# Will this change to a Trainium2 kernel pass its check?

The kernel runs 3 model parts in a row (gemma1b, dsv2, olmo1) on the 8 cores of one Trainium2 chip. It is written with Tile and Bass and kept as a source tree under src/, which a build step joins into one file. The check builds it, runs it in the instruction-level simulator with the race detector on, and compares the outputs with a reference. The source before the change passes.

## The change

~~~diff
--- a/src/dsv2/mlp.py
+++ b/src/dsv2/mlp.py
@@ -17,11 +17,11 @@
     sb, (c0, n), size = k.sb, GROUPS[g], HIDDEN[j][1]
     for w, bank, out in (("d_gate", banks[0], sb["d_a"]), ("d_up", banks[1], sb[f"d_hid{g}"])):
         t = _product(k, g, j, w, bank)
-        k.dve.wait(t, k.m["r2", half(g)[0]], k.m.get("d_a free"), k.m["d_zeros"])
+        k.dve.wait(t, k.m["r2", half(g)[0]], k.m.get("d_a free") if j == 0 else None, k.m["d_zeros"])
         k.m["d_ab", g] = k.banks.free[bank] = tt(k.dve, out[0:size, j, 0:n], k.banks.acc(bank, size, n), sb["r2"][0:size, c0 : c0 + n], ALU.mult)
-def act(k, g):
+def act(k, g, j0=0, j1=6):
     sb, n, size = k.sb, GROUPS[g][1], HIDDEN[-1][1]
-    parts = ((slice(0, 128), slice(0, 5)), (slice(0, size), slice(5, 6)))
+    parts = [(slice(0, 128), slice(j0, min(j1, 5)))] * (j0 < 5) + [(slice(0, size), slice(5, 6))] * (j1 == 6)
     k.act.wait(k.m["d_ab", g])
     for rows, tiles in parts:
         s = activate(k, sb["d_a"][rows, tiles, 0:n], sb["d_a"][rows, tiles, 0:n], ACT.Silu)
--- a/src/dsv2/out.py
+++ b/src/dsv2/out.py
@@ -33,7 +33,7 @@
     a = k.banks.free[bank] = copy(k.dve, sb["xg_src"].bitcast(F32)[:, g, 128:129], k.banks.acc(bank, 128, 1))
     before = [k.m["y0b", 2]] if g else []
     k.m["xg", g] = k.exchange.gather(sb[f"xg{g}"].bitcast(I32)[:], sb["xg_src"].bitcast(I32)[:, g, :], "R p c -> S p R c", after=[a, k.m["xg_src", g], *before])
-def token_scales(k, g, bank):
+def start_scales(k, g):
     sb = k.sb
     total, scale = sb.tiny(f"x2_total{g}", [128, 1], F32), sb.tiny(f"x2_scale{g}", [128, 1], F32)
     k.dve.wait(k.m["xg", g])
@@ -42,8 +42,10 @@
     k.dve.wait(a)
     a = ts(k.dve, total[:], total[:], 1.0 / 2048, ALU.mult, EPS, ALU.add)
     k.pool.wait(a, k.pool.last)
-    a = tt(k.pool, scale[:], total[:], sb["minus_half"][:], ALU.pow)
-    k.pe.wait(a, k.m["ident_f"], k.banks.free[bank])
+    k.m["x2_scale", g] = tt(k.pool, scale[:], total[:], sb["minus_half"][:], ALU.pow)
+def end_scales(k, g, bank):
+    sb, scale = k.sb, k.sb[f"x2_scale{g}"]
+    k.pe.wait(k.m["x2_scale", g], k.m["ident_f"], k.banks.free[bank])
     t = mm(k, k.banks.acc(bank, 128, 128), scale[:].to_broadcast([128, 128]), sb["ident_f"][:], True, True, mark=True)
     k.dve.wait(t)
     k.m["r2", g] = k.banks.free[bank] = copy(k.dve, sb["r2"][:, _cols(g)], k.banks.acc(bank, 128, 128))
--- a/src/phases/dsv2.py
+++ b/src/phases/dsv2.py
@@ -45,6 +45,7 @@
     attend.mix(k, 0, 0, 6)
     attend.mix(k, 0, 1, 7)
     finish.rows(k, 0, (4, 5))
+    warm(k, 6, 2)
     lift_half(k, 1, (4, 5, 0, 1))
     k.m["kT free"] = k.m["up done", 2]
     for chunk, free in ((0, k.m["query", 1, 1]), (1, k.m["query", 1, 1]), (2, [k.m["kn", 1, 1], k.m["d_v", 1]])):
--- a/src/phases/last.py
+++ b/src/phases/last.py
@@ -1,4 +1,5 @@
 from src.common import act_tables
+from src.common.warm import warm
 from src.dsv2 import mlp, out, rows
 from src.gemma1b import finish
 from src.olmo1 import attend, inputs, project
@@ -16,7 +17,9 @@
         for n in quads:
             mlp.down(k, g, n // 2, n % 2, banks[n], n % 2 == 1)
     act_tables.use(k, "silu")
-    out.token_scales(k, 0, 5)
+    out.start_scales(k, 0)
+    warm(k, 8, 0)
+    out.end_scales(k, 0, 5)
     for j in range(6):
         up(0, j)
     mlp.act(k, 0)
@@ -27,21 +30,22 @@
     up(1, 1)
     turn_keys(k, (4, 5), 8, 9)
     up(1, 2)
+    up(1, 3)
     mlp.finish(k, 0, 6)
     project.send(k)
     finish.rows(k, 2, (4, 5))
-    up(1, 3)
     turn_keys(k, (6, 7), 10, 11)
+    out.start_scales(k, 1)
     for part in (0, 1):
         inputs.load_values(k, part, k.m["keys read", part + 4])
     inputs.load_wo(k, k.m["y1b", 0])
     up(1, 4)
     up(1, 5)
-    out.token_scales(k, 1, 4)
+    out.end_scales(k, 1, 4)
     mlp.act(k, 1)
     act_tables.use(k, "exp")
+    project.center(k, 4)
     up(2, 0)
-    project.center(k, 4)
     down(1, 0, 1)
     for i in range(3):
         project.project(k, i, 5)
@@ -50,11 +54,10 @@
     inputs.load_values(k, 4, k.m["rows", "y0_2"].read)
     inputs.load_values(k, 5, k.m["d_y", 1].read)
     project.rotate(k, 4, 5)
-    up(2, 1)
+    up(2, 1), up(2, 2)
     attend.scores(k, 0, 96, 4)
-    up(2, 2)
+    up(2, 3)
     attend.turn_scores(k, 4, 5, 6)
-    up(2, 3)
     attend.softmax(k, 5, 6)
     mlp.finish(k, 1, 7)
     for name in ("y0_0", "y0_1", "y0_2"):
@@ -64,14 +67,16 @@
     attend.turn_probs(k, 5, 6)
     attend.mix(k, 0, 96, 4)
     k.finished.output(k.pool, "y1_0")
+    act_tables.use(k, "silu")
+    mlp.act(k, 2, 0, 5)
     up(2, 5)
-    act_tables.use(k, "silu")
-    mlp.act(k, 2)
+    mlp.act(k, 2, 5, 6)
     down(2, 0, 1)
     o_out.w_o(k, 4)
     down(2, 2)
     o_out.rows(k, 5)
     down(2, 3)
+    warm(k, 12, 7)
     mlp.finish(k, 2, 6)
     k.pool.wait(k.exchange.all_read)
     rows.rows(k, 1, 5)
~~~

## Review

The diff changes the waits and the Silu split in src/dsv2/mlp.py: the wait on "d_a free" now holds for j == 0 alone, and act takes j0 and j1. This look is to find out where "d_a free" is set, what act signals, and what k.m["d_ab", g] records when act reads part of d_a.

~~~text
$ cat -n src/dsv2/mlp.py | sed -n '1,70p'
1	from src.common.kit import ACT, ALU
2	from src.common.ops import act_copy, activate, copy, mm, tt
3	from src.dsv2.config import FF, GROUPS, HIDDEN, half
4	def _product(k, g, j, w, bank):
5	    (_, n), (h, c0), h0 = GROUPS[g], half(g), HIDDEN[j][0]
6	    k.pe.wait(k.m["d_pad"], k.m[w], k.m["xg", h], k.banks.free[bank])
7	    for kt in range(16):
8	        t = mm(k, k.banks.acc(bank, 128, n), k.sb[w][:, FF * kt + h0 : FF * kt + h0 + 128], k.sb[f"xg{h}"][:, kt // 2, 128 * (kt % 2) + c0 : 128 * (kt % 2) + c0 + n],
9	               kt == 0, kt == 15, mark=kt == 15)
10	    return t
11	def zero_rows(k):
12	    for g in range(3):
13	        for rows in (slice(32, 64), slice(64, 128)):
14	            k.pool.wait(k.pool.last)
15	            k.m["d_zeros"] = k.pool.done(k.nc.gpsimd.memset(k.sb[f"d_hid{g}"][rows, 5, :], 0.0))
16	def up_tile(k, g, j, banks):
17	    sb, (c0, n), size = k.sb, GROUPS[g], HIDDEN[j][1]
18	    for w, bank, out in (("d_gate", banks[0], sb["d_a"]), ("d_up", banks[1], sb[f"d_hid{g}"])):
19	        t = _product(k, g, j, w, bank)
20	        k.dve.wait(t, k.m["r2", half(g)[0]], k.m.get("d_a free"), k.m["d_zeros"])
21	        k.m["d_ab", g] = k.banks.free[bank] = tt(k.dve, out[0:size, j, 0:n], k.banks.acc(bank, size, n), sb["r2"][0:size, c0 : c0 + n], ALU.mult)
22	def act(k, g):
23	    sb, n, size = k.sb, GROUPS[g][1], HIDDEN[-1][1]
24	    parts = ((slice(0, 128), slice(0, 5)), (slice(0, size), slice(5, 6)))
25	    k.act.wait(k.m["d_ab", g])
26	    for rows, tiles in parts:
27	        s = activate(k, sb["d_a"][rows, tiles, 0:n], sb["d_a"][rows, tiles, 0:n], ACT.Silu)
28	    k.dve.wait(s)
29	    for rows, tiles in parts:
30	        hid = sb[f"d_hid{g}"][rows, tiles, :]
31	        k.m["d_hid", g] = k.m["d_a free"] = tt(k.dve, hid, sb["d_a"][rows, tiles, 0:n], hid, ALU.mult)
32	def down(k, g, i, quad, bank, on_act):
33	    sb, n, src = k.sb, GROUPS[g][1], k.sb[f"d_y_src{g}"]
34	    y = k.banks.acc(bank, 128, 4 * n).rearrange("p (s t) -> p s t", s=4)
35	    k.pe.wait(k.m["d_down"], k.m["d_hid", g], k.banks.free[bank])
36	    for s in range(4):
37	        m = 2 * (4 * quad + s) + i
38	        for j in range(6):
39	            t = mm(k, y[:, s, :], sb["d_down"][:, j, 128 * m : 128 * m + 128], sb[f"d_hid{g}"][:, j, :], j == 0, j == 5, mark=j == 5)
40	    lane = k.act if on_act else k.dve
41	    lane.wait(t)
42	    out = src[:, 4 * quad : 4 * quad + 4, i, :]
43	    e = k.banks.free[bank] = act_copy(k, out, y) if on_act else copy(k.dve, out, y)
44	    k.m["d_y part", g, i, quad] = e
45	    if i and quad:
46	        parts = [k.m["d_y part", g, a, b] for a in (0, 1) for b in (0, 1)]
47	        k.m["d_y", g] = k.exchange.scatter(sb[f"d_y_dst{g}"][:], src[:], "R p S i t -> S p R i t", after=parts)
48	def finish(k, g, bank):
49	    sb, (c0, n) = k.sb, GROUPS[g]
50	    y = k.banks.acc(bank, 128, 2 * n)
51	    k.pe.wait(k.m["d_y", g], k.banks.free[bank])
52	    for r in range(8):
53	        t = mm(k, y, k.c["ident"], sb[f"d_y_dst{g}"][:, r, :, :], r == 0, r == 7, mark=r == 7)
54	    k.dve.wait(t)
55	    cols, y = slice(c0, c0 + n), y.rearrange("p (i t) -> p i t", i=2)
56	    k.m["y1b", g] = k.banks.free[bank] = tt(k.dve, sb["y1b"][:, :, cols], y, sb["x2"][:, :, cols], ALU.add)
~~~

The lines show k.m["d_a free"] set at line 31 of src/dsv2/mlp.py by the DVE multiply, and k.m["d_ab", g] overwritten by each product's multiply at line 21. The diff reorders steps in src/phases/last.py. This look asks which banks the down steps take and what order the steps had before the change.

~~~text
$ cat -n src/phases/last.py | sed -n '1,80p'
1	from src.common import act_tables
2	from src.dsv2 import mlp, out, rows
3	from src.gemma1b import finish
4	from src.olmo1 import attend, inputs, project
5	from src.olmo1 import out as o_out
6	from src.phases.keys import turn_keys
7	from src.phases.mlp import UP
8	def stream_for_olmo1(k):
9	    for i in range(3):
10	        for k0 in (0, 8):
11	            inputs.load_projection(k, i, k0, k0 + 8, ())
12	    inputs.load_values(k, 2, k.m["keys read", 2])
13	def dsv2_mlp_and_olmo1(k):
14	    up = lambda g, j: mlp.up_tile(k, g, j, UP[j % 2])
15	    def down(g, *quads, banks=(0, 1, 2, 3)):
16	        for n in quads:
17	            mlp.down(k, g, n // 2, n % 2, banks[n], n % 2 == 1)
18	    act_tables.use(k, "silu")
19	    out.token_scales(k, 0, 5)
20	    for j in range(6):
21	        up(0, j)
22	    mlp.act(k, 0)
23	    up(1, 0)
24	    down(0, 0, 1, 2, 3, banks=(4, 5, 6, 7))
25	    turn_keys(k, (4, 5), 6, 7)
26	    inputs.load_values(k, 3, k.m["keys read", 3])
27	    up(1, 1)
28	    turn_keys(k, (4, 5), 8, 9)
29	    up(1, 2)
30	    mlp.finish(k, 0, 6)
31	    project.send(k)
32	    finish.rows(k, 2, (4, 5))
33	    up(1, 3)
34	    turn_keys(k, (6, 7), 10, 11)
35	    for part in (0, 1):
36	        inputs.load_values(k, part, k.m["keys read", part + 4])
37	    inputs.load_wo(k, k.m["y1b", 0])
38	    up(1, 4)
39	    up(1, 5)
40	    out.token_scales(k, 1, 4)
41	    mlp.act(k, 1)
42	    act_tables.use(k, "exp")
43	    up(2, 0)
44	    project.center(k, 4)
45	    down(1, 0, 1)
46	    for i in range(3):
47	        project.project(k, i, 5)
48	    project.token_scales(k, 4)
49	    down(1, 2, 3)
50	    inputs.load_values(k, 4, k.m["rows", "y0_2"].read)
51	    inputs.load_values(k, 5, k.m["d_y", 1].read)
52	    project.rotate(k, 4, 5)
53	    up(2, 1)
54	    attend.scores(k, 0, 96, 4)
55	    up(2, 2)
56	    attend.turn_scores(k, 4, 5, 6)
57	    up(2, 3)
58	    attend.softmax(k, 5, 6)
59	    mlp.finish(k, 1, 7)
60	    for name in ("y0_0", "y0_1", "y0_2"):
61	        k.finished.output(k.sp, name)
62	    up(2, 4)
63	    rows.rows(k, 0, 7)
64	    attend.turn_probs(k, 5, 6)
65	    attend.mix(k, 0, 96, 4)
66	    k.finished.output(k.pool, "y1_0")
67	    up(2, 5)
68	    act_tables.use(k, "silu")
69	    mlp.act(k, 2)
70	    down(2, 0, 1)
71	    o_out.w_o(k, 4)
72	    down(2, 2)
73	    o_out.rows(k, 5)
74	    down(2, 3)
75	    mlp.finish(k, 2, 6)
76	    k.pool.wait(k.exchange.all_read)
77	    rows.rows(k, 1, 5)
~~~

The lines show the former order: up(2, 5) before the switch to silu and act(2), and banks 4 to 7 given to the first down steps. The diff adds warm calls on banks 0, 2 and 7. This look asks where warm is defined and which calls to it the source already holds.

~~~text
$ grep -rnE 'warm|UP =|token_scales\(|"x2_scale|minus_half' src
src/olmo1/project.py:29:def token_scales(k, bank):
src/gemma1b/turn_x.py:31:def token_scales(k):
src/phases/last.py:19:    out.token_scales(k, 0, 5)
src/phases/last.py:40:    out.token_scales(k, 1, 4)
src/phases/last.py:48:    project.token_scales(k, 4)
src/phases/mlp.py:5:UP = ((0, 2), (1, 3))
src/phases/attention.py:2:from src.common.warm import warm
src/phases/attention.py:23:    warm(k, 12, 7)
src/phases/attention.py:35:    turn_x.token_scales(k)
src/phases/attention.py:70:    warm(k, 8, 5)
src/phases/attention.py:75:        warm(k, 4, 5)
src/phases/dsv2.py:1:from src.common.warm import warm
src/phases/dsv2.py:63:    warm(k, 3, 0)
src/phases/dsv2.py:70:    warm(k, 3, 0)
src/common/warm.py:2:def warm(k, n, bank):
src/common/consts.py:43:    nc.gpsimd.memset(sb.tiny("minus_half", [128, 1], F32)[:], -0.5)
src/dsv2/out.py:36:def token_scales(k, g, bank):
src/dsv2/out.py:38:    total, scale = sb.tiny(f"x2_total{g}", [128, 1], F32), sb.tiny(f"x2_scale{g}", [128, 1], F32)
src/dsv2/out.py:45:    a = tt(k.pool, scale[:], total[:], sb["minus_half"][:], ALU.pow)
~~~

The grep gives warm at src/common/warm.py:2, and UP at src/phases/mlp.py:5 as banks (0, 2) for even j and (1, 3) for odd j. Bank 7 and bank 0 were each warmed elsewhere. This look asks what warm writes, what it waits on, and whether it records a release of the bank.

~~~text
$ cat -n src/common/warm.py | sed -n '1,20p'
1	from src.common.ops import mm
2	def warm(k, n, bank):
3	    k.pe.wait(k.m["ones"], k.banks.free[bank])
4	    ones = k.sb["ones"][:]
5	    for _ in range(n):
6	        t = mm(k, k.banks.acc(bank, 128, 512), ones, ones.unsqueeze(1).to_broadcast([128, 4, 128]), True, True, mark=_ == n - 1)
7	    k.banks.free[bank] = t
~~~

The grep names the warm call sites src/phases/dsv2.py:63 and 70, and the diff puts warm(k, 6, 2) after the rows step in that file. This look asks which steps hold bank 2 before and after that place, and which ran just before the new warm.

~~~text
$ cat -n src/phases/dsv2.py | sed -n '1,80p'
1	from src.common.warm import warm
2	from src.dsv2 import attend, inputs, lift, mlp, out, project
3	from src.gemma1b import finish
4	from src.olmo1 import inputs as o_inputs
5	from src.olmo1 import project as o_project
6	from src.phases.keys import turn_keys
7	from src.phases.mlp import gemma1b_down
8	def queries(k, g, banks):
9	    for part, bank in zip((2, 0, 1), banks):
10	        project.query_tile(k, g, part, bank)
11	    project.rotate_queries(k, g, banks[0])
12	def lift_half(k, g, banks):
13	    a, b, c, d = banks
14	    lift.latent_squares(k, g)
15	    lift.keys(k, g, 0, a)
16	    lift.keys(k, g, 1, b)
17	    lift.latent_scales(k, g, c)
18	    lift.values(k, g, d)
19	    lift.scale_keys(k, g, 0, a)
20	    lift.scale_keys(k, g, 1, b)
21	def stream_for_mlp(k, part):
22	    if part == 0:
23	        for k0 in (4, 8):
24	            inputs.load_up(k, "gate", k0, k0 + 4, k.m["y", 0])
25	    elif part == 1:
26	        for name, k0 in (("gate", 12), ("up", 0), ("up", 4), ("up", 8), ("up", 12)):
27	            inputs.load_up(k, name, k0, k0 + 4, k.m["kvT", 0])
28	    else:
29	        inputs.load_down(k, range(6), k.m["xg", 0])
30	def dsv2_attention(k):
31	    project.latents(k, 0, 4)
32	    project.rotate_keys(k, 0, 3)
33	    queries(k, 0, (5, 6, 7))
34	    gemma1b_down(k, 2)
35	    stream_for_mlp(k, 1)
36	    lift_half(k, 0, (4, 5, 2, 3))
37	    attend.scores(k, 0, 0, 6)
38	    attend.scores(k, 0, 1, 7)
39	    attend.softmax(k, 0, (6, 7))
40	    project.latents(k, 1, 4)
41	    project.rotate_keys(k, 1, 3)
42	    queries(k, 1, (5, 0, 1))
43	    attend.turn_probs(k, 0, 0, 2)
44	    attend.turn_probs(k, 0, 1, 3)
45	    attend.mix(k, 0, 0, 6)
46	    attend.mix(k, 0, 1, 7)
47	    finish.rows(k, 0, (4, 5))
48	    lift_half(k, 1, (4, 5, 0, 1))
49	    k.m["kT free"] = k.m["up done", 2]
50	    for chunk, free in ((0, k.m["query", 1, 1]), (1, k.m["query", 1, 1]), (2, [k.m["kn", 1, 1], k.m["d_v", 1]])):
51	        o_inputs.load_keys(k, chunk, free)
52	    attend.scores(k, 1, 0, 4)
53	    attend.scores(k, 1, 1, 5)
54	    attend.softmax(k, 1, (4, 5))
55	    finish.start(k, 2, 0)
56	    finish.end(k, 2, 1)
57	    attend.turn_probs(k, 1, 0, 2)
58	    attend.turn_probs(k, 1, 1, 3)
59	    attend.mix(k, 1, 0, 6)
60	    attend.mix(k, 1, 1, 7)
61	    out.w_o(k, 0, 4)
62	    out.residual(k, 0, 4)
63	    warm(k, 3, 0)
64	    out.send(k, 0, 2)
65	    turn_keys(k, (0, 1), 0, 1, 2)
66	    out.w_o(k, 1, 5)
67	    stream_for_mlp(k, 2)
68	    o_inputs.load_keys(k, 3, k.m["d_out", 1])
69	    out.residual(k, 1, 5)
70	    warm(k, 3, 0)
71	    out.send(k, 1, 2)
72	    turn_keys(k, (6, 7), 3, 4, 5)
73	    for chunk in (4, 5):
74	        o_inputs.load_keys(k, chunk, k.m["keys read", chunk - 4])
75	    finish.rows(k, 1, (2, 3))
76	    o_project.prepare(k)
77	    mlp.zero_rows(k)
~~~

The look at warm shows that it waits on k.banks.free[bank] and then stores its own matmul mark there, and dsv2.py places bank 2 under turn_probs at line 43 before the new warm. This look, following k.banks in those lines, asks what free and acc are.

~~~text
$ cat -n src/common/banks.py | sed -n '1,30p'
1	from concourse import mybir
2	class Banks:
3	    def __init__(self, nc):
4	        self.f32 = [nc.alloc_psum_tensor(f"bank{b}", [128, 512], mybir.dt.float32) for b in range(8)]
5	        self.bf16 = [t.bitcast(mybir.dt.bfloat16) for t in self.f32]
6	        self.free = [None] * 8
7	    def acc(self, b, n, cols, first=0):
8	        return self.f32[b][0:n, first : first + cols]
9	    def turn(self, b, n, cols, first=0):
10	        return self.bf16[b][0:n, first : first + cols]
~~~

The look at dsv2.py shows the d_zeros step at line 77 and no placement of d_a. The tile d_a loses its wait for j above 0, so this look asks where d_a, d_hid and r2 are placed and named over the source, and who else shares those bytes.

~~~text
$ grep -rnE 'd_a\b|d_hid|"ones"|"r2"|GROUPS|def half|def wait|def tiny|def done|def mm|def place|banks\.free\[' src
src/olmo1/project.py:19:    k.m["o_c"] = k.banks.free[bank] = tt(k.dve, sb["o_c"][:], y, over_tiles(mean, 16), ALU.subtract)
src/olmo1/project.py:25:    k.pe.wait(k.m["o_cg"], k.m["o_w", i], k.banks.free[bank] if i == 0 else None)
src/olmo1/project.py:34:    k.m["o_scale"] = k.banks.free[bank] = rsqrt(k, scale[:], scale[:], var, 1.0, sb["eps"][:])
src/olmo1/project.py:40:    k.m["o_vT"] = k.banks.free[qkv_bank] = tt(dve, sb["o_vT"][:].rearrange("p (h b) -> p h b", h=2), qkv[:, 4:6, :], over_tiles(sb["o_scale"][:], 2), ALU.mult)
src/olmo1/project.py:41:    k.pe.wait(a, k.m["o_rot"], k.banks.free[bank])
src/olmo1/project.py:47:    k.m["o_qxk"] = k.banks.free[bank] = tt(dve, sb["o_qxk"][:], sb["o_q"][:], rot[:, 96:192], ALU.mult)
src/olmo1/plan.py:2:def place(k):
src/olmo1/attend.py:5:    k.pe.wait(k.m["o_q"], k.m["o_kT"], k.banks.free[bank] if first == 0 else None)
src/olmo1/attend.py:11:    a = k.banks.free[s_bank] = copy(k.dve, sb["o_s"][:], k.banks.acc(s_bank, 128, PAIRS))
src/olmo1/attend.py:12:    k.pe.wait(k.m["o_qxk"], k.m["ones_f"], k.banks.free[new_bank])
src/olmo1/attend.py:14:    k.pe.wait(a, k.m["ident_f"], k.banks.free[bank])
src/olmo1/attend.py:29:    k.banks.free[bank] = k.banks.free[new_bank] = a
src/olmo1/attend.py:39:    k.pe.wait(k.m["o_p"], k.banks.free[bank])
src/olmo1/attend.py:42:    k.m["o_pT"] = k.banks.free[bank] = copy(k.dve, sb["o_pT"][:], k.banks.turn(bank, 128, PAIRS))
src/olmo1/attend.py:43:    k.pe.wait(k.m["o_w_new"], k.banks.free[new_bank])
src/olmo1/attend.py:47:    k.m["o_new v"] = k.banks.free[new_bank] = tt(k.dve, sb["o_qxk"][:], sb["o_vT"][:], w, ALU.mult)
src/olmo1/attend.py:50:    k.pe.wait(k.m["o_pT"], k.m["o_v"], k.banks.free[bank] if first == 0 else None)
src/olmo1/attend.py:56:        a = k.banks.free[bank] = tt(k.dve, sb["o_q"][:], out, sb["o_qxk"][:], ALU.add)
src/olmo1/out.py:5:    k.pe.wait(k.m["o_mix"], k.m["o_wo"], k.banks.free[bank])
src/olmo1/out.py:11:    k.m["y2b"] = k.banks.free[bank] = tt(k.dve, y2[:], out, sb["y1b"][:, :, 0:48], ALU.add)
src/olmo1/out.py:14:    k.pe.wait(k.m["y2b"], k.banks.free[bank])
src/olmo1/out.py:18:    a = k.banks.free[bank] = copy(k.dve, tok[:], k.banks.turn(bank, 48, 256))
src/olmo1/keys.py:5:    k.pe.wait(k.m["keys", chunk], k.banks.free[bank])
src/olmo1/keys.py:13:    e = k.banks.free[bank] = act_copy(k, out, src) if on_act else copy(k.dve, out, src)
src/gemma1b/config.py:9:GROUPS, EACH = 3, 16
src/gemma1b/inputs.py:5:from src.gemma1b.config import FF, GROUPS, HIDDEN, KT, PAD, WINDOW
src/gemma1b/inputs.py:21:    k.m["x48"] = [k.stream.load(x48[16 * g : 16 * g + 16, :], x[bass.ds(k.sp_pid * 16 + 128 * g, 16), :]) for g in range(GROUPS)]
src/gemma1b/tables.py:4:    k.pe.wait(k.m["g_n"], k.m["ones"], k.banks.free[bank])
src/gemma1b/tables.py:5:    k.m["head gains"] = mm(k, k.banks.acc(bank, 128, 512), k.sb["ones"][0:1, :], k.sb["head_gains"][0:1, :], True, True, mark=True)
src/gemma1b/tables.py:18:    k.banks.free[bank] = k.m["table", what]
src/gemma1b/mlp.py:7:        pe.wait(k.m["hT", g], k.m[w], k.m["pad"], k.banks.free[bank])
src/gemma1b/mlp.py:13:            a = k.banks.free[bank] = activate(k, sb["act1"][0:size, slot, :], k.banks.acc(bank, size, 128), ACT.Gelu_apprx_tanh)
src/gemma1b/mlp.py:16:    k.banks.free[banks[1]] = k.m["act1 free", slot] = k.m["hid", g, j] = e
src/gemma1b/mlp.py:20:        k.pe.wait(k.m["hT", g], k.banks.free[bank])
src/gemma1b/mlp.py:25:        k.m["late", g] = k.banks.free[bank] = copy(k.dve, out[0:size, j, :], k.banks.acc(bank, size, 128))
src/gemma1b/mlp.py:42:    pe.wait(k.m["w_down"], k.banks.free[bank])
src/gemma1b/mlp.py:51:    e = k.banks.free[bank] = act_copy(k, out, y) if on_act else copy(k.dve, out, y)
src/gemma1b/mlp.py:58:    k.pe.wait(k.m["y", g], k.banks.free[bank])
src/gemma1b/turn_x.py:8:    k.pe.wait(k.m["consts"], k.banks.free[b])
src/gemma1b/turn_x.py:16:    k.banks.free[b] = e
(139 lines in all)
~~~

The file banks.py shows free as one mark per bank with None at the start, and acc adds no guard of its own. The grep was cut at 40 of 139 lines, and those 40 did not show d_a placed; they name a place function in src/olmo1/plan.py, so src/dsv2 likely has its plan. This look asks where d_a, d_hid and r2 lie and what shares their bytes.

~~~text
$ cat -n src/dsv2/plan.py | sed -n '1,70p'
1	from src.common.kit import BF, F32
2	from src.dsv2.config import FF, GROUPS, PAD
3	def place(k):
4	    row = k.sb.row
5	    row("C", 0, ("d_wq", [128, 9, 384], BF), ("d_wkv", [128, 9, 192], BF), ("d_lift", [128, 4, 512], BF), ("d_wo", [128, 16, 256], BF),
6	        ("d_down", [128, 6, 2048], BF))
7	    row("C", 27264, ("d_wq_raw", [128, 16, 384], BF), ("d_wkv_raw", [128, 16, 192], BF))
8	    row("A", 0, ("d_gate", [128, 16 * FF + PAD], BF), ("d_up", [128, 16 * FF + PAD], BF))
9	    at = row("D", 43712, *((f"yr{h}", [128, 8, 11, 16], BF) for h in (0, 1)),
10	             *((f"kvT{h}", [128, 512], BF) for h in (0, 1)), *((f"kv_src{h}", [128, 64], BF) for h in (0, 1)),
11	             *((f"k_raw{h}", [128, 128], BF) for h in (0, 1)))
12	    at = row("D", at, ("qn", [128, 2, 256], BF), ("q_raw", [128, 256], BF), ("q_rot", [128, 256], BF), ("d_t1", [128, 128], F32),
13	        ("d_t2", [128, 128], F32), ("d_cosT", [128, 256], BF), ("d_sinT", [128, 256], BF), ("d_mix_src", [128, 2, 128], BF),
14	        ("k_rot", [128, 256], BF), ("kn", [128, 2, 256], BF), ("fold", [128, 384], F32))
15	    assert k.sb.at["fold"] == 58304 and at <= 60096
16	    row("D", 60096, ("x2", [128, 2, 256], F32))
17	    row("D", 0, ("lat_sq0", [128, 4, 128], BF), ("lat_r0", [128, 128], F32), ("d_prob0", [128, 2, 128], F32), ("d_probn0", [128, 2, 128], BF),
18	        ("d_probT0", [128, 2, 128], BF), ("d_v", [128, 2, 256], BF), ("d_mix0", [128, 8, 2, 128], BF))
19	    row("D", 8704, ("lat_sq1", [128, 4, 128], BF), ("lat_r1", [128, 128], F32), ("d_probn1", [128, 2, 256], BF), ("d_probT1", [128, 2, 256], BF))
20	    row("D", 13312, ("d_mix1", [128, 8, 2, 128], BF))
21	    row("D", 17408, ("xg1", [128, 8, 258], BF), ("d_prob1", [128, 2, 256], F32))
22	    row("D", 27136, ("xg0", [128, 8, 258], BF), ("xg_src", [128, 2, 258], BF))
23	    row("D", 12288, ("x2_sq", [128, 2, 256], BF))
24	    row("D", 0, ("r2", [128, 256], F32), ("d_a", [128, 6, 128], BF))
25	    row("D", 3584, ("y1_tok", [128, 2, 256], BF), *((f"d_hid{g}", [128, 6, n], BF) for g, (_, n) in enumerate(GROUPS)), ("y1b", [128, 2, 256], BF))
26	    row("D", 8704, *((f"d_y_src{g}", [128, 8, 2, n], BF) for g, (_, n) in enumerate(GROUPS)))
27	    for g, place_ in enumerate((58560, 43712, 32768)):
28	        row("D", place_, (f"d_y_dst{g}", [128, 8, 2, GROUPS[g][1]], BF))
~~~

The plan puts r2 at D 0 and d_a behind it, with y1_tok and d_hid from D 3584, so d_a (1024 + 1536 = 2560) ends below them. Open hazards: bank 2 under warm(k, 6, 2), bank 7 under warm(k, 12, 7), the life of ones, DVE order at d_a, an early DVE block on xg1. This look, from dsv2.py lines 43 to 46, asks whether turn_probs frees bank 2 only after its copy.

~~~text
$ cat -n src/dsv2/attend.py | sed -n '1,70p'
1	from src.common.ops import act_copy, copy, mm, turn
2	from src.common.softmax import row_softmax
3	from src.dsv2.config import SCALE
4	def scores(k, g, h, bank):
5	    sb, rot, keys, q = k.sb, slice(64 * h, 64 * h + 64), 128 * (g + 1), slice(128 * g, 128 * g + 128)
6	    k.pe.wait([(k.m["kn", i, h], k.m["k_rot", i]) for i in range(g + 1)], k.m["query", g, h], k.m["q_rot", g], k.banks.free[bank])
7	    s = k.banks.acc(bank, 128, keys)
8	    mm(k, s, sb["qn"][:, h, q], sb["kn"][:, h, 0:keys], True, False)
9	    mm(k, s, sb["q_rot"][rot, q], sb["k_rot"][rot, 0:keys], False, False)
10	    t = mm(k, s[:, keys - 128 : keys], k.c["ident"], k.c["tri"], False, True, mark=True)
11	    k.m["d_scores", g, h] = (s, t, sb[f"d_prob{g}"][:, h, :], sb[f"d_probn{g}"][:, h, :])
12	def softmax(k, g, banks):
13	    k.act.wait(k.m["y", 2].read if g else None)
14	    done, reads = row_softmax(k, f"d{g}", [k.m["d_scores", g, 0], k.m["d_scores", g, 1]], SCALE)
15	    for h in (0, 1):
16	        k.m["d_prob", g, h], k.banks.free[banks[h]] = done[h], reads[h]
17	def turn_probs(k, g, h, bank):
18	    sb = k.sb
19	    k.pe.wait(k.m["d_prob", g, h], k.banks.free[bank])
20	    for b in range(g + 1):
21	        t = turn(k, k.banks.turn(bank, 128, 128, 128 * b), sb[f"d_probn{g}"][:, h, 128 * b : 128 * b + 128], k.c["ident"], mark=b == g)
22	    k.dve.wait(t)
23	    k.m["d_probT", g, h] = k.banks.free[bank] = copy(k.dve, sb[f"d_probT{g}"][:, h, :], k.banks.turn(bank, 128, 128 * (g + 1)))
24	def mix(k, g, h, bank):
25	    sb, out = k.sb, k.banks.acc(bank, 128, 128)
26	    k.pe.wait(k.m["d_probT", g, h], [k.m["d_v", i] for i in range(g + 1)], k.banks.free[bank])
27	    for b in range(g + 1):
28	        t = mm(k, out, sb["d_v"][:, b, 128 * h : 128 * h + 128], sb[f"d_probT{g}"][:, h, 128 * b : 128 * b + 128], b == 0, b == g, mark=b == g)
29	    k.act.wait(t, k.m["d_mix", 0].read if g else None)
30	    e = k.banks.free[bank] = act_copy(k, sb["d_mix_src"][:, h, :], out)
31	    if h:
32	        k.m["d_mix", g] = k.exchange.gather(sb[f"d_mix{g}"][:], sb["d_mix_src"][:], "R p h t -> S p R h t", after=[e, k.m["y0b", 2] if g else None])
~~~

The plan left open who frees bank 7 and where ones lives. By the diff and the listing of last.py, warm(k, 12, 7) follows rows.rows(k, 0, 7) and finish(k, 1, 7). This look asks what rows does with its bank, where the ones tile is placed and written, and where tiny and wait are defined.

~~~text
$ grep -rnE '"ones"|def (tiny|row|wait|done|rows|alloc|place|__getitem__)\b|banks\.(acc|turn|free).*bank.*tok|at\[name\]|"y0b"' src
src/olmo1/plan.py:2:def place(k):
src/olmo1/out.py:12:def rows(k, bank):
src/olmo1/out.py:18:    a = k.banks.free[bank] = copy(k.dve, tok[:], k.banks.turn(bank, 48, 256))
src/gemma1b/tables.py:4:    k.pe.wait(k.m["g_n"], k.m["ones"], k.banks.free[bank])
src/gemma1b/tables.py:5:    k.m["head gains"] = mm(k, k.banks.acc(bank, 128, 512), k.sb["ones"][0:1, :], k.sb["head_gains"][0:1, :], True, True, mark=True)
src/gemma1b/plan.py:4:def place(k):
src/gemma1b/finish.py:16:    k.m["y0b", g] = k.m["norm free", g % 2] = tt(k.dve, y, sb[f"yg{g % 2}"][:], sb["x1"][:, :, own(g)], ALU.add)
src/gemma1b/finish.py:18:        k.m["y0 sq", g] = squares(k, y, k.m["y0b", g], sb[f"nsq{g % 2}"][:])
src/gemma1b/finish.py:21:    ones = [sb["twos"][:] if kt < 7 else sb["ones"][:] for kt in range(KT)]
src/gemma1b/finish.py:26:                                      "R p f -> S p R f", after=[a, k.m["y0b", g]])
src/gemma1b/finish.py:27:def rows(k, g, banks):
src/gemma1b/finish.py:29:    k.pe.wait(k.m["y0b", g])
src/common/finished.py:13:    def done(self):
src/common/warm.py:3:    k.pe.wait(k.m["ones"], k.banks.free[bank])
src/common/warm.py:4:    ones = k.sb["ones"][:]
src/common/arena.py:17:        self.at[name] = at
src/common/arena.py:20:    def tiny(self, name, shape, dtype):
src/common/arena.py:27:    def row(self, zone, at, *items):
src/common/arena.py:35:    def __getitem__(self, name):
src/common/lanes.py:9:    def done(self, inst):
src/common/lanes.py:14:    def wait(self, *marks):
src/common/consts.py:41:    for name, value in (("ones", 1.0), ("twos", 2.0), ("over512", 2.0**-9), ("over2048", 2.0**-11)):
src/common/norms.py:20:    sums, t = column_sums(k, bank, pieces, ones or k.sb["ones"][:], [ready, k.m["ones"]])
src/dsv2/rows.py:2:def rows(k, tile, bank):
src/dsv2/rows.py:8:    e = k.banks.free[bank] = copy(k.dve, sb["y1_tok"][:, tile, :], k.banks.turn(bank, 128, 256))
src/dsv2/plan.py:3:def place(k):
src/dsv2/attend.py:32:        k.m["d_mix", g] = k.exchange.gather(sb[f"d_mix{g}"][:], sb["d_mix_src"][:], "R p h t -> S p R h t", after=[e, k.m["y0b", 2] if g else None])
src/dsv2/out.py:29:    k.pe.wait(k.m["x2_sq", g], k.m["ones"], k.banks.free[bank])
src/dsv2/out.py:31:        t = mm(k, k.banks.acc(bank, 128, 1), sb["x2_sq"][:, m, _cols(g)], sb["ones"][:, 0:1], m == 0, m == 1, mark=m == 1)
src/dsv2/out.py:34:    before = [k.m["y0b", 2]] if g else []
src/build.py:181:    def place(name):
~~~

Line 23 of attend.py gives turn_probs' bank to the DVE copy's mark, and src/dsv2/rows.py:8 does the same for bank 7. The grep also names wait at src/common/lanes.py:14. This look asks whether a DVE wait at j == 0 stands in the engine's order ahead of the later multiplies, and how marks count.

~~~text
$ cat -n src/common/lanes.py | sed -n '1,60p'
1	class Mark:
2	    def __init__(self, sem, value):
3	        self.sem, self.value = sem, value
4	class Lane:
5	    def __init__(self, tc, eng, name):
6	        self.eng, self.name = eng, name
7	        self.sem = tc.alloc_semaphore(f"lane_{name}")
8	        self.count, self.seen = 0, {}
9	    def done(self, inst):
10	        inst.then_inc(self.sem, 1)
11	        self.count += 1
12	        self.last = Mark(self.sem, self.count)
13	        return self.last
14	    def wait(self, *marks):
15	        want = {}
16	        for m in flat(marks):
17	            if m.value > max(want.get(id(m.sem), (0,))[0], self.seen.get(id(m.sem), 0)):
18	                want[id(m.sem)] = (m.value, m.sem)
19	        for key, (value, sem) in want.items():
20	            self.eng.wait_ge(sem, value)
21	            self.seen[key] = value
22	def flat(marks):
23	    for m in marks:
24	        if m is None:
25	            continue
26	        if isinstance(m, (list, tuple)):
27	            yield from flat(m)
28	        else:
29	            yield m
~~~

The same grep names tiny and __getitem__ at src/common/arena.py:20 and 35, and ones among the constants at src/common/consts.py:41. This look asks whether tiny tiles keep their bytes to the end, and whether k.sb["x2_scale0"] in end_scales finds the tile that start_scales made.

~~~text
$ cat -n src/common/arena.py | sed -n '1,50p'
1	from concourse import mybir
2	BASE = 16512
3	ZONES = {"CONST": (0, 8192), "A": (8192, 46080), "B": (54272, 49152), "C": (103424, 47232), "D": (150656, 62176)}
4	SIZE = {mybir.dt.bfloat16: 2, mybir.dt.float32: 4}
5	class Arena:
6	    def __init__(self, nc):
7	        self.nc, self.tensors, self.tiny_at = nc, {}, ZONES["CONST"][0]
8	        self.at = {}
9	        self.used = set()
10	        nc.alloc_sbuf_tensor("arena", [128, sum(size for _, size in ZONES.values()) // 2], mybir.dt.bfloat16)
11	    def put(self, name, shape, dtype, zone, at):
12	        size = SIZE[dtype]
13	        for n in shape[1:]:
14	            size *= n
15	        start, room = ZONES[zone]
16	        assert at % 32 == 0 and at + size <= room, (name, zone, at, size, room)
17	        self.at[name] = at
18	        self.tensors[name] = self.nc.alloc_sbuf_tensor_at(name, list(shape), dtype, offset=BASE + start + at)
19	        return self.tensors[name]
20	    def tiny(self, name, shape, dtype):
21	        size = SIZE[dtype]
22	        for n in shape[1:]:
23	            size *= n
24	        at, self.tiny_at = self.tiny_at, self.tiny_at + (size + 31) // 32 * 32
25	        self.used.add(name)
26	        return self.put(name, shape, dtype, "CONST", at)
27	    def row(self, zone, at, *items):
28	        for name, shape, dtype in items:
29	            size = SIZE[dtype]
30	            for n in shape[1:]:
31	                size *= n
32	            self.put(name, shape, dtype, zone, at)
33	            at += (size + 31) // 32 * 32
34	        return at
35	    def __getitem__(self, name):
36	        self.used.add(name)
37	        return self.tensors[name]
~~~

Lines 14 to 21 of src/common/lanes.py issue a wait on the engine at once and skip values already seen; arena.py never reuses tiny bytes, since tiny_at only grows, and looks tiles up by name. Left unread: the bodies of the olmo1 steps and of the exchange, where the moved center and the earlier wait on xg1 stay open. Question to the check: does the changed kernel pass?

## Verdict

1. The "d_a free" wait falls away for j > 0. mlp.py:20 issues it at j == 0, and lanes.py:14-21 puts it on DVE ahead of the later multiplies and skips a repeated value. Only up(2, 5) would have met a new mark, from act(2, 0, 5). It writes slice 5 of d_a and d_hid2, while that act touches slices 0 to 4. Closed.
2. Split act: the first part waits on up(2, 4), the second on up(2, 5), through k.m["d_ab", 2]. down waits on the last DVE mark of the second. Closed.
3. Warm banks: warm.py:3-7 waits on the bank's free mark and sets a new one. Bank 2 was released by the copy at attend.py:23 and bank 7 by rows.py:8. Bank 0 went next to up(0, 0), which waits on the same mark at mlp.py:6. Closed for the lines read.
4. Split scales: PE waits on x2_scale by its mark; arena.py:20-37 keeps the tile by name in bytes of its own. Closed.
5. plan.py:24-25: r2 and d_a end at D 2560, below 3584. Closed.
6. Open: DVE now blocks earlier on xg1, whose gather was issued before this phase with its sources; a cycle is unlikely. The bodies behind project.center, which moves ahead of up(2, 0), were not read; a lost order there weighs most, but its bank 4 is released by the copy in end_scales. The likely outcome is a pass.

Forecast: passes.

## The check

~~~text
tile_stack_gemma1b_dsv2_olmo1.py: 47 modules, 1617 lines
Relative error of output 0 in the simulator: 4.993e-03
Relative error of output 1 in the simulator: 6.619e-03
Relative error of output 2 in the simulator: 7.562e-03
1 passed
~~~

## What the pass rests on

The check answered that the changed kernel passes. The split act rests on the wait on k.m["d_ab", g], which the call act(2, 5, 6) meets after up(2, 5). Since mlp.py imports activate from src.common.ops, this look asks where activate is defined and what it calls, and whether a wait on ACT stands there as well.

~~~text
$ grep -rnE 'def (activate|act_copy|tt|mm)|wait|done\(' src/common/ops.py
2:def mm(k, out, lhsT, rhs, start, stop, mark=False):
4:    return k.pe.done(inst) if mark else None
7:    return k.pe.done(inst) if mark else None
8:def activate(k, out, in_, func, scale=1.0, bias=None, accum=None):
10:    return k.act.done(k.nc.scalar.activation(out, in_, func, scale=scale, accum_out=accum, **kw))
11:def act_copy(k, out, in_, scale=1.0):
13:def tt(lane, out, a, b, op):
14:    return lane.done(lane.eng.tensor_tensor(out=out, in0=a, in1=b, op=op))
17:        return lane.done(lane.eng.tensor_scalar(out=out, in0=a, scalar1=s1, scalar2=None, op0=op0))
18:    return lane.done(lane.eng.tensor_scalar(out=out, in0=a, scalar1=s1, scalar2=s2, op0=op0, op1=op1))
20:    return lane.done(lane.eng.scalar_tensor_tensor(out=out, in0=a, scalar=s, in1=b, op0=op0, op1=op1))
23:    k.act.wait(t)
26:    return lane.done(lane.eng.tensor_copy(out=out, in_=a))
28:    return k.dve.done(k.nc.vector.reduce_max(out=out, in_=a, axis=X))
~~~

mlp.py now holds the split act. This look asks how the lines of act stand in the changed file, so that the patch can take the wait from the second part alone and keep it for the first part.

~~~text
$ cat -n src/dsv2/mlp.py | sed -n '16,35p'
16	def up_tile(k, g, j, banks):
17	    sb, (c0, n), size = k.sb, GROUPS[g], HIDDEN[j][1]
18	    for w, bank, out in (("d_gate", banks[0], sb["d_a"]), ("d_up", banks[1], sb[f"d_hid{g}"])):
19	        t = _product(k, g, j, w, bank)
20	        k.dve.wait(t, k.m["r2", half(g)[0]], k.m.get("d_a free") if j == 0 else None, k.m["d_zeros"])
21	        k.m["d_ab", g] = k.banks.free[bank] = tt(k.dve, out[0:size, j, 0:n], k.banks.acc(bank, size, n), sb["r2"][0:size, c0 : c0 + n], ALU.mult)
22	def act(k, g, j0=0, j1=6):
23	    sb, n, size = k.sb, GROUPS[g][1], HIDDEN[-1][1]
24	    parts = [(slice(0, 128), slice(j0, min(j1, 5)))] * (j0 < 5) + [(slice(0, size), slice(5, 6))] * (j1 == 6)
25	    k.act.wait(k.m["d_ab", g])
26	    for rows, tiles in parts:
27	        s = activate(k, sb["d_a"][rows, tiles, 0:n], sb["d_a"][rows, tiles, 0:n], ACT.Silu)
28	    k.dve.wait(s)
29	    for rows, tiles in parts:
30	        hid = sb[f"d_hid{g}"][rows, tiles, :]
31	        k.m["d_hid", g] = k.m["d_a free"] = tt(k.dve, hid, sb["d_a"][rows, tiles, 0:n], hid, ALU.mult)
32	def down(k, g, i, quad, bank, on_act):
33	    sb, n, src = k.sb, GROUPS[g][1], k.sb[f"d_y_src{g}"]
34	    y = k.banks.acc(bank, 128, 4 * n).rearrange("p (s t) -> p s t", s=4)
35	    k.pe.wait(k.m["d_down"], k.m["d_hid", g], k.banks.free[bank])
~~~

The grep gave activate at lines 8 to 10 of src/common/ops.py: a marked instruction with no wait among the printed lines. In mlp.py, line 25 is the wait that act meets between the up multiplies and Silu. The question to the run: does taking this wait from act(2, 5, 6) alone leave Silu unordered with the up(2, 5) write to d_a?

The change lets Silu run on slices 0 to 4 of d_a while up(2, 5) is still to come, so the ACT lane's earlier wait covers up(2, 4) at most. The second wait at mlp.py:25 orders the DVE write of slice 5 (line 21) before ACT's Silu reads and overwrites that slice in place (line 27). Without it for j0 == 5, nothing read orders the two engines there, and ACT can run on past the DVE write. The kernel should fail with a data race between that DVE write and Silu on d_a.

~~~diff
--- a/src/dsv2/mlp.py
+++ b/src/dsv2/mlp.py
@@ -22,7 +22,7 @@
 def act(k, g, j0=0, j1=6):
     sb, n, size = k.sb, GROUPS[g][1], HIDDEN[-1][1]
     parts = [(slice(0, 128), slice(j0, min(j1, 5)))] * (j0 < 5) + [(slice(0, size), slice(5, 6))] * (j1 == 6)
-    k.act.wait(k.m["d_ab", g])
+    k.act.wait(k.m["d_ab", g] if j0 == 0 else None)
     for rows, tiles in parts:
         s = activate(k, sb["d_a"][rows, tiles, 0:n], sb["d_a"][rows, tiles, 0:n], ACT.Silu)
     k.dve.wait(s)
~~~

Data race: the race detector should report a RaceCondition on d_a, slice 5, between the DVE multiply at src/dsv2/mlp.py:21 and the ACT Silu at line 27.

~~~text
tile_stack_gemma1b_dsv2_olmo1.py: 47 modules, 1617 lines
E   concourse.bass_interp.WorkerFailure: Worker process crashed during simulation: 2 (exit code 1), 3 (exit code 1), 4 (exit code 1), 6 (exit code 1), 8 (exit code 1)
E   Worker 2 raised RuntimeError: Attempt to read data for sbuf tensor timed_kernel/d_a_202 (id: 115) accessed memory that's potentially conflicting with
E     - timed_kernel/d_prob0_186 (debug: Some(OpDebugInfo(OpDebugInfoData { op_name: None, tensorizer_id: None, filename: Some("tile_stack_gemma1b_dsv2_olmo1.py"), lineno: Some(21), bass_funcname: Some("common_arena__Arena.put"), kernel_name: Some("test_tile_stack_gemma1b_dsv2_olmo1:timed_kernel"), 
E    [len(self.mem_ids) = 191]
E   caused by RuntimeError: in instruction I-4081: OpDebugInfo(OpDebugInfoData { op_name: None, tensorizer_id: None, filename: Some("tile_stack_gemma1b_dsv2_olmo1.py"), lineno: Some(285), bass_funcname: Some("common_ops__activate"), kernel_name: Some("test_tile_stack_gemma1b_dsv2_olmo1:timed_kernel"), 
E   (The other workers' errors are in this exception's `raised`, and on stderr.)
1 failed
~~~

## Why

In src/dsv2/mlp.py, act splits Silu for group 2. act(2, 5, 6) waits on k.m["d_ab", 2], by then the DVE mark of up(2, 5), before ACT reads slice 5 of d_a. Removing this wait made the check fail. That run bears out this wait alone; the runs do not isolate the dropped "d_a free" waits, the warm banks, the split scales or the moved steps.

The try slipped in forecasting a RaceCondition. The check instead stopped an activate instruction reading d_a, whose bytes potentially conflicted with d_prob0, which src/dsv2/plan.py places over part of d_a, slice 5 included. The missing order likely left those bytes so.

In both passing versions, each Silu on d_a followed an ACT wait on the mark of the group's latest up multiply; the version lacking it for slice 5 failed.

Read before the verdict: src/dsv2/mlp.py:1-70, src/phases/last.py:1-80, src/common/warm.py:1-20, src/phases/dsv2.py:1-80, src/common/banks.py:1-30, src/dsv2/plan.py:1-70, src/dsv2/attend.py:1-70, src/common/lanes.py:1-60, src/common/arena.py:1-50.
